# Will this change to a Trainium2 kernel pass its check?

The kernel runs 3 model parts in a row (internlm, longf, tinymoe) on the 8 cores of one Trainium2 chip. It is written with Tile and Bass and kept as a source tree under src/, which a build step joins into one file. The check builds it, runs it in the instruction-level simulator with the race detector on, and compares the outputs with a reference. The source before the change passes.

## The change

~~~diff
--- a/src/common/program.py
+++ b/src/common/program.py
@@ -13,7 +13,7 @@
         self.flips = Banks(self.arena, [0, 1])
         self.spread = Banks(self.arena, [2, 3, 4, 5])
         self.pairs = Banks(self.arena, [2, 3])
-        self.wide = Banks(self.arena, [2, 3, 4, 5], width=2)
+        self.wide = Banks(self.arena, [4, 5, 0, 1], width=2)
         self.turns = Banks(self.arena, [5, 4])
         self.mixes = Banks(self.arena, [5])
         self.heads = Banks(self.arena, [7, 6])
--- a/src/common/softmax.py
+++ b/src/common/softmax.py
@@ -3,7 +3,10 @@
     for n, score in enumerate(scores):
         low, bias, total = (small[:, m, n : n + 1] for m in range(3))
         nc.vector.reduce_max(low, score, axis=FREE, negate=True)
-        nc.vector.tensor_single_scalar(bias, low, scale, ALU.mult)
+        if scale == 1.0:
+            bias = low
+        else:
+            nc.vector.tensor_single_scalar(bias, low, scale, ALU.mult)
         nc.scalar.activation(weights[n], score, FN.Exp, bias=bias, scale=scale, accum_out=total)
 def normalize(nc, weights, small):
     for n, tile in enumerate(weights):
--- a/src/longf/attention.py
+++ b/src/longf/attention.py
@@ -3,7 +3,7 @@
 from src.common.pe import chain, flip
 from src.common.softmax import softmax
 from src.common.types import BF16, CORES, F32, P
-from src.longf.config import HEAD, HEADS, NEAR, NEAR_TILES, SCALE, TILES
+from src.longf.config import HEAD, HEADS, NEAR, NEAR_TILES, TILES
 @dataclass(frozen=True)
 class Group:
     queries: slice
@@ -23,18 +23,17 @@
     out = k.scores.take("score2", [group.count, width], F32)
     mine = slice(h * HEAD, (h + 1) * HEAD)
     keys = plan.qkT[mine, 1, group.keys[0] * P : (group.keys[-1] + 1) * P]
-    k.nc.tensor.matmul(out[:], lhsT=plan.qkT[mine, 0, group.queries], rhs=keys, start=True, stop=False)
-    adds = masks(k, plan, group)
-    for last, (at, mask) in enumerate(adds, 1):
-        pair = (k.consts.ident[: group.count, : group.count], mask[:])
-        chain(k.nc, out[:, at : at + mask.shape[-1]], [pair], start=False, stop=last == len(adds))
+    for n, (at, mask) in enumerate(masks(k, plan, group)):
+        lhsT = k.consts.ident[: group.count, : group.count]
+        k.nc.tensor.matmul(out[:, at : at + mask.shape[-1]], lhsT=lhsT, rhs=mask[:], start=n == 0, stop=False, skip_group_check=True)
+    k.nc.tensor.matmul(out[:], lhsT=plan.qkT[mine, 0, group.queries], rhs=keys, start=False, stop=True, skip_group_check=True)
     return out
 def score_heads(k, plan, group):
     plan.scored[group] = [score(k, plan, group, h)[:] for h in range(HEADS)]
 def soften(k, plan, group):
     tiles = plan.weighted[group] = [plan.weights.take() for _ in range(HEADS)]
     flat = [t[: group.count].rearrange("t j r -> t (j r)")[:, : len(group.keys) * P] for t in tiles]
-    softmax(k.nc, flat, plan.scored[group], SCALE, plan.small.take()[: group.count])
+    softmax(k.nc, flat, plan.scored[group], 1.0, plan.small.take()[: group.count])
 def weigh(k, plan, group):
     score_heads(k, plan, group)
     soften(k, plan, group)
@@ -50,9 +49,8 @@
 def mix_values(k, plan, group, out):
     sums = k.sums.take("mix2", [P, group.count], F32)
     for h in range(HEADS):
-        at = 2 * HEADS * HEAD + h * HEAD
         turned = plan.weighted[group][h]
-        pairs = [(plan.qkv[:, key, at : at + HEAD], turned[:, n, : group.count]) for n, key in enumerate(group.keys)]
+        pairs = [(plan.v[:, key, h * HEAD : (h + 1) * HEAD], turned[:, n, : group.count]) for n, key in enumerate(group.keys)]
         chain(k.nc, sums[h * HEAD : (h + 1) * HEAD, :], pairs)
     copy(k.nc, "act", out, sums[:] if group.count == NEAR else sums[:].rearrange("e (s t) -> e s t", s=CORES))
 def owned(plan, j):
--- a/src/longf/near.py
+++ b/src/longf/near.py
@@ -65,9 +65,10 @@
         wide_chain(k, plan.near_down, pairs, False, True, [h])
         copy(k.nc, engine, part[:, HALVES[h]], plan.near_down[h][:])
     rows.scatter(link, plan.near_parts[:], part[:])
-def sum_parts(k, link, plan):
-    out = half_tiles(k, "near_sum", NEAR_OWN)
-    wide_chain(k, out, [(plan.near_owners[:], plan.near_parts[:])], True, True)
-    norm_rows(k, plan, plan.near_rows[:], out)
+def sum_parts(k, plan):
+    plan.near_sums = half_tiles(k, "near_sum", NEAR_OWN)
+    wide_chain(k, plan.near_sums, [(plan.near_owners[:], plan.near_parts[:])], True, True)
+def norm_sums(k, link, plan):
+    norm_rows(k, plan, plan.near_rows[:], plan.near_sums)
     rows.gather(link, plan.near_out_rows[:], plan.near_rows[:])
 
--- a/src/longf/plan.py
+++ b/src/longf/plan.py
@@ -1,7 +1,7 @@
 from src.common.arena import D
 from src.common.memory import BIASES, EARLY, GATHERED, LATE, WEIGHTS2, WORK, WORK_END, X_OWN, Y_ALL
 from src.common.types import BF16, CORES, F32, P
-from src.longf.config import HALF, HEADS, HIDDEN_STEPS, NEAR, NEAR_OWN, NEAR_TILES, OWN, QKV, ROWS, STEPS, TILES, TOKENS, WIDTH
+from src.longf.config import HALF, HEAD, HEADS, HIDDEN_STEPS, NEAR, NEAR_OWN, NEAR_TILES, OWN, QKV, ROWS, STEPS, TILES, TOKENS, WIDTH
 class Plan:
     def __init__(self, k):
         a = k.arena
@@ -21,7 +21,7 @@
         self.weights = s.ring("weights2", [P, 3, P], BF16, 4, "attn2-crit2")
         self.weightsT = s.ring("weights2T", [P, 3, P], BF16, 4, "attn2-crit2")
         self.small = s.ring("small2", [P, 4, HEADS], F32, 4, "attn2-crit2")
-        self.qkv = s.take("qkv2", [P, TILES, QKV], BF16, "attn2-crit2")
+        self.v = s.take("v2", [P, TILES, HEADS * HEAD], BF16, "attn2-crit2")
         self.qkT = s.take("qk2T", [P, 2, TOKENS], BF16, "attn2-crit2")
         self.near_mask = s.take("near_mask", [NEAR, NEAR_TILES * P], BF16, "attn2-crit2")
         s = k.area(WORK, WORK_END - 1760)
@@ -48,7 +48,7 @@
         s = k.area(D + 1536, D + 3520)
         self.norms = s.take("norms", [P, 2, HALF], BF16, "attn2-ffn2")
         self.params = s.take("params", [P, 2 * STEPS + 1, 8], F32, "attn2-ffn2")
-        s = k.area(WORK_END - 1760, WORK_END - 128)
+        s = k.area(WORK_END - 1760, WORK_END - 160)
         self.scratch = s.ring("scratch2", [P, 24], F32, 2, "crit2-ffn2")
     def _own(self, k):
         s = k.area(X_OWN, Y_ALL)
--- a/src/longf/qkv.py
+++ b/src/longf/qkv.py
@@ -1,15 +1,23 @@
 from src.common.evac import copy
-from src.common.pe import chain, flip
-from src.common.types import BF16, F32, P
-from src.longf.config import HEAD, HEADS, QKV, ROW_QKV, ROWS, STEPS
+from src.common.pe import chain
+from src.common.types import F32, P
+from src.longf.config import HEAD, HEADS, ROW_QKV, ROWS, SCALE, STEPS
 WIDE = HEADS * HEAD
-def project(k, plan, j):
-    out = k.sums.take("qkv2", [P, QKV], F32)
-    bias = (k.consts.row(ROW_QKV, ROWS, P), plan.rows[:, 0:QKV])
-    chain(k.nc, out[:], [bias, *((plan.flipped[j][:, s, :], plan.w_qkv[:, s, :]) for s in range(STEPS))])
-    copy(k.nc, "act", plan.qkv[:, j, :], out[:])
-def flip_heads(k, plan, j):
-    bank = k.flips.take("flip", [P, 2, P], BF16)
-    flip(k.nc, bank, [plan.qkv[:, j, n * WIDE : (n + 1) * WIDE] for n in range(2)], k.consts.ident)
-    copy(k.nc, "dve", plan.qkT[:, :, j * P : (j + 1) * P], bank[:])
+QUERY, KEY, VALUE = range(3)
+def columns(which):
+    return slice(which * WIDE, (which + 1) * WIDE)
+def project(k, plan, j, *parts):
+    out, ones = k.sums.take("qkv2", [P, len(parts), P], F32), k.consts.row(ROW_QKV, ROWS, P)
+    for n, which in enumerate(parts):
+        bias, w = plan.rows[:, columns(which)], plan.w_qkv[:, :, columns(which)]
+        steps = [(plan.flipped[j][:, s, :], w[:, s, :]) for s in range(STEPS)]
+        pairs = [(ones, bias), *steps] if which == VALUE else [(bias, ones), *((w, xT) for xT, w in steps)]
+        chain(k.nc, out[:, n, :], pairs)
+    for n, which in enumerate(parts):
+        if which == VALUE:
+            copy(k.nc, "act", plan.v[:, j, :], out[:, n, :])
+        elif which == KEY:
+            copy(k.nc, "dve", plan.qkT[:, KEY, j * P : (j + 1) * P], out[:, n, :])
+        else:
+            k.nc.scalar.mul(plan.qkT[:, QUERY, j * P : (j + 1) * P], out[:, n, :], SCALE)
 
--- a/src/longf/tokens.py
+++ b/src/longf/tokens.py
@@ -6,7 +6,9 @@
     return before.y_near[FIRST_TILE + j][:]
 def flip_tokens(k, plan, before, j):
     plan.flipped[j] = plan.xT.take() if j < TILES - 1 else plan.last_xT
-    bank = k.flips.take("flip", [P, STEPS, P], BF16)
-    flip(k.nc, bank, cut(rows_of(before, j)), k.consts.ident)
-    copy(k.nc, "act" if j == TILES - 1 else "dve", plan.flipped[j][:], bank[:])
+    blocks, half = cut(rows_of(before, j)), STEPS // 2
+    for h, engine in enumerate(("dve", "act")):
+        bank, mine = k.flips.take("flip", [P, half, P], BF16), slice(h * half, (h + 1) * half)
+        flip(k.nc, bank, blocks[mine], k.consts.ident)
+        copy(k.nc, engine, plan.flipped[j][:, mine, :], bank[:])
 
--- a/src/schedule.py
+++ b/src/schedule.py
@@ -111,7 +111,8 @@
             lambda: near.lift(k, p),
             lambda: near.begin_lower(k, p),
             lambda: near.lower(k, self.link, p),
-            lambda: near.sum_parts(k, self.link, p),
+            lambda: near.sum_parts(k, p),
+            lambda: near.norm_sums(k, self.link, p),
         )
         near_attention = (
             lambda: attention2.score_heads(k, p, group),
@@ -140,8 +141,7 @@
             "flip_rows": lambda: params2.flip_rows(k, p),
             "spread_norm": lambda n: own.spread_norm(k, p, n),
             "flip2": lambda j: tokens2.flip_tokens(k, p, self.one, j),
-            "project2": lambda j: qkv2.project(k, p, j),
-            "flip_heads2": lambda j: qkv2.flip_heads(k, p, j),
+            "project2": lambda j, *parts: qkv2.project(k, p, j, *parts or (qkv2.KEY, qkv2.QUERY, qkv2.VALUE)),
             "links": lambda n: (own_links, last_links)[n](),
             "load_heads": lambda: self.load(loads2.head_loads(k, p, self.pool_core)),
             "load_biases": lambda: self.load(loads2.bias_loads(k, p, self.core)),
@@ -185,8 +185,9 @@
             "load_small": lambda: self.load(loads3.small_loads(k, p)),
             "load_lift": lambda x, *which: self.load(loads3.lift_loads(k, p, x, which or (0, 1))),
             "load_lower": lambda x: self.load(loads3.lower_loads(k, p, x)),
-            "widen_gain": lambda: k.nc.scalar.copy(p.gain[:], p.gain_raw[:]),
+            "merge_gains": lambda: tokens3.merge_gains(k, p, self.two),
             "flip3": lambda: tokens3.flip_tokens(k, p, self.two),
+            "keep3": lambda: tokens3.keep_tokens(k, p, self.two),
             "scales": lambda: tokens3.scales(k, p),
             "factors": lambda: tokens3.factors(k, p),
             "lift": lift,
--- a/src/score.py
+++ b/src/score.py
@@ -43,7 +43,6 @@
 near_consts = step("near_consts")
 flip2 = step("flip2")
 project2 = step("project2")
-flip_heads2 = step("flip_heads2")
 links = step("links")
 load_own = step("load_own")
 weigh2 = step("weigh2")
@@ -66,7 +65,8 @@
 load_small = step("load_small")
 flip_rows = step("flip_rows")
 scales = step("scales")
-widen_gain = step("widen_gain")
+merge_gains = step("merge_gains")
+keep3 = step("keep3")
 flip3 = step("flip3")
 factors = step("factors")
 lift = step("lift")
@@ -87,27 +87,26 @@
     square(4, 1), add_squares(4), mix(3), q(4, 0), near_part(3), q(4, 1), raise_heads(4), turn(4),
 )
 CROSSING = (
-    near_sum(1), q(0, 0), near_sum(2), q(0, 1), raise_query(), near_sum(3), wake(16), mark_sent(1), load_lift(1, 1, after=1),
-    load_lift(0, 1),
-    flip_heads(4), score(4), flip2(0), begin_weights(4), project2(0), flip2(1), flip_heads2(0), project2(1), wake(8), flip_heads2(1), flip2(2),
-    project2(2), mark(2), hold_sends(2), heads(1), flip_heads2(2), wake(6),
+    near_sum(1), wake(10), near_sum(2), wake(10), near_sum(3), wake(10), mark_sent(1), load_lift(1, 1, after=1), load_lift(0, 1),
+    flip2(0), project2(0), flip2(1), project2(1), wake(4), flip2(2), project2(2, 1, 2), mark(2), hold_sends(2), heads(1),
 )
 LONGF = (
     near_attend(0), near_attend(1), near(0), wake(16), near_attend(2), near_attend(3), heads(2), mark_sent(3),
     load_lift(0, 0, after=3), load_lower(0), load_small(),
-    end_weights(4), flip_weights(4), flip_rows(), mix(4), wake(16),
-    near(1), near_part(4, "act", "act"), far_out(1), near(2), near(3), near(4), far_copy(1), wake(8), near(5), near(6), heads(3),
-    near_sum(4), far_out(2), wake(8),
-    near(7), heads(4), mark_sent(4), load_lift(2, 1, after=4), load_lift(2, 0), far_copy(2), turn_query(), far_out(3), far_copy(3), flip2(3),
-    project2(3), flip_query(), weigh2(0), flip_heads2(3), score(0), widen_gain(),
+    flip_heads(4), score(4), project2(2, 0), q(0, 0), begin_weights(4), q(0, 1), raise_query(), flip_rows(),
+    near(1), far_out(1), near(2), near(3), far_copy(1), near(4), wake(8), near(5), near(6), heads(3),
+    end_weights(4), far_out(2), far_copy(2), flip_weights(4), wake(8), mix(4),
+    near(7), near_part(4, "act", "act"), near(8), heads(4), mark_sent(4), load_lift(2, 1, after=4), load_lift(2, 0),
+    merge_gains(), turn_query(), far_out(3), far_copy(3), weigh2(0), flip_query(), wake(8),
 )
 TINYMOE = (
-    flip3(), begin_weights(0), weigh2(1), flip_weights2(0), lift(0, 0), mix2(0), end_weights(0), lift(0, 1), flip_weights2(1), weigh2(2),
-    flip_weights(0), lift(0, 2), mix2(1), mix(0), heads(0), weigh2(3), lift(0, 3), flip_weights2(2), far_out(4), far_copy(4), mix2(2),
-    flip_weights2(3), mix2(3), load_own(), links(0), own(0), near_part(0), load_lower(1), load_lift(3),
-    load_lower(2), lift(1, 0), scales(), lift(1, 1), far_out(0), lift(1, 2), far_copy(0), factors(), gate(0), lift(1, 3), gate(1),
-    spread_norm(0), spread_norm(1), first_sum(), lower(0), lift(2, 0), lift(2, 1), own(1), lift(2, 2), lift(2, 3), own(2), mark_sent(6),
-    load_lift(4, after=6), load_lower(3), load_lower(4), gate(2), lower(1), expert(3), own_lift(0), own_lift(1), own_lift(2),
+    flip3(), keep3(), lift(0, 0), flip_weights2(0), mix2(0), weigh2(1), lift(0, 1), near_sum(4), score(0), lift(0, 2), begin_weights(0),
+    flip_weights2(1), mix2(1), lift(0, 3), end_weights(0), scales(), lift(1, 0), flip_weights(0), factors(), lift(1, 1), mix(0), heads(0),
+    gate(0), flip2(3), far_out(4), far_copy(4), project2(3), lift(1, 2), weigh2(2), lift(1, 3), weigh2(3), gate(1), flip_weights2(2),
+    flip_weights2(3), mix2(2), mix2(3), load_own(), links(0), own(0), near_part(0), load_lower(1), load_lift(3),
+    load_lower(2), far_out(0), far_copy(0), lift(2, 0), lift(2, 1),
+    spread_norm(0), spread_norm(1), first_sum(), lower(0), lift(2, 2), lift(2, 3), own(1), gate(2), lower(1), own(2), mark_sent(6),
+    load_lift(4, after=6), load_lower(3), load_lower(4), expert(3), own_lift(0), own_lift(1), own_lift(2),
     own_lower(0), own_lower(1), own_lower(2), own(3), own_lower(3), own_lower(4), own_lower(5), own(4), links(1), send_far(),
     store_near(1, 2, 3, 4), store_far(), expert(4), own(5), lower(4), finish(0), own(6), own(7), finish(1), finish(2),
 )
--- a/src/tinymoe/experts.py
+++ b/src/tinymoe/experts.py
@@ -1,11 +1,12 @@
 from src.common.pe import chain
 from src.common.types import ALU, F32, FN, P
 from src.tinymoe.config import BANK_COLUMNS, EXPERTS, HIDDEN_STEPS, SOURCE_WIDTH, STEPS, TOKENS, WIDTH
+from src.tinymoe.tokens import ORDER
 def lift_banks(k, count=2):
     return [k.lifts.take("lift", [P, HIDDEN_STEPS, TOKENS], F32) for _ in range(count)]
 def lift_matrix(k, plan, w, bank, steps):
     for f in steps:
-        last = chain(k.nc, bank[:, f, :], [(w[:, s, f * P : (f + 1) * P], plan.hT[:, s, :]) for s in range(STEPS)])
+        last = chain(k.nc, bank[:, f, :], [(w[:, s, f * P : (f + 1) * P], plan.hT[:, s, :]) for s in ORDER])
     return last
 def lift(k, plan, x, quarter, sums):
     which, half = divmod(quarter, 2)
--- a/src/tinymoe/plan.py
+++ b/src/tinymoe/plan.py
@@ -33,9 +33,9 @@
         self.yT = d.take("yT", [P, source, TOKENS], BF16, "moe-moe2")
         self.squares = d.take("squares", [P, source, TOKENS], BF16, "moe")
         self.hidden = k.area(D, D + 1536).ring("hidden3", [P, HIDDEN_STEPS, TOKENS], BF16, 2, "moe-moe2")
-        s = k.area(WORK_END - 128, WORK_END)
+        s = k.area(WORK_END - 160, WORK_END)
         self.gain_raw = s.take("gain3", [P, STEPS // 2, 2], BF16, "attn2-moe2")
-        self.gain = s.take("gain3_wide", [P, STEPS // 2, 2], F32, "attn2-moe2")
+        self.merged = s.take("merged", [P, 2, STEPS], F32, "attn2-moe2")
         self.gates = s.take("gates", [TOKENS, EXPERTS], BF16, "attn2-moe2")
         s = k.area(D + 28_672, D + 36_864)
         self.parts = s.take("parts3", [TOKENS, CORES, COLUMNS], BF16, "ffn2-out")
--- a/src/tinymoe/tokens.py
+++ b/src/tinymoe/tokens.py
@@ -1,20 +1,31 @@
-from src.common.evac import scaled
 from src.common.norms import scale_and_shift
 from src.common.pe import chain, flip
 from src.common.types import ALU, BF16, F32, FN, P
+from src.longf.config import NORMS, ROW_NORMS
 from src.longf.params import norm_of, pair_columns
 from src.tinymoe.config import EPS, EXPERTS, SOURCE_WIDTH, STEPS, TOKENS
 SOURCE_STEPS = SOURCE_WIDTH // P
+ORDER = [n + at for n in range(SOURCE_STEPS) for at in range(0, STEPS, SOURCE_STEPS)]
+def merge_gains(k, plan, before):
+    for which in range(2):
+        row = ROW_NORMS + NORMS.index(("g_m", "b_m")[which])
+        source = before.params[:, SOURCE_STEPS : 2 * SOURCE_STEPS, row]
+        for at in range(0, STEPS, SOURCE_STEPS):
+            gain = plan.gain_raw[:].rearrange("p s b -> p (s b)")[:, at : at + SOURCE_STEPS]
+            k.nc.vector.tensor_tensor(plan.merged[:, which, at : at + SOURCE_STEPS], source, gain, ALU.mult)
 def flip_tokens(k, plan, before):
-    for b, engine in enumerate(("act", "dve")):
-        bank, mine = k.flips.take("flip", [P, SOURCE_STEPS // 2, TOKENS], BF16), range(b, SOURCE_STEPS, 2)
-        flip(k.nc, bank, [before.near_out_rows[:, pair_columns(n)] for n in mine], k.consts.ident)
-        for n in mine:
-            gain, bias = norm_of(before, "m", n, pairs=True)
-            scale_and_shift(k.nc, engine, plan.yT[:, n, :], bank[:, n // 2, :], gain, bias)
-    for n in range(STEPS):
-        engine = "act" if n % 4 == 3 else "dve"
-        scaled(k.nc, engine, plan.hT[:, n, :], plan.yT[:, n % SOURCE_STEPS, :], plan.gain[:, n // 2, n % 2 : n % 2 + 1])
+    plan.banks = []
+    for b in range(2):
+        bank = k.flips.take("flip", [P, SOURCE_STEPS // 2, TOKENS], BF16)
+        flip(k.nc, bank, [before.near_out_rows[:, pair_columns(n)] for n in range(b, SOURCE_STEPS, 2)], k.consts.ident)
+        plan.banks.append(bank)
+    for n in ORDER:
+        gain, bias = (plan.merged[:, which, n : n + 1] for which in range(2))
+        scale_and_shift(k.nc, ("dve", "act")[n % 2], plan.hT[:, n, :], plan.banks[n % 2][:, n % SOURCE_STEPS // 2, :], gain, bias)
+def keep_tokens(k, plan, before):
+    for n in range(SOURCE_STEPS):
+        gain, bias = norm_of(before, "m", n, pairs=True)
+        scale_and_shift(k.nc, ("dve", "act")[n % 2], plan.yT[:, n, :], plan.banks[n % 2][:, n // 2, :], gain, bias)
 def scales(k, plan):
     nc = k.nc
     nc.scalar.activation(plan.squares[:], plan.yT[:], FN.Square)
~~~

## Review

No result is at hand yet. The bank list of wide moves from 2 to 5 to the list 4, 5, 0, 1. Which other rings in src/common/program.py share banks 0, 1, 4 and 5?

~~~text
$ cat -n src/common/program.py | sed -n '1,70p'
1	from src.common.arena import END, SMALL, Area, Arena, Banks
2	from src.common.consts import Consts
3	from src.common.order import Marks
4	from src.common.stream import Stream
5	CONSTANTS_END = SMALL + 1376
6	class Program:
7	    def __init__(self, tc, ins, outs, stack):
8	        self.tc, self.nc, self.ins, self.outs = tc, tc.nc, ins, outs
9	        self.arena = Arena(tc, stack)
10	        self.consts = Consts(self.nc, Area(self.arena, SMALL, CONSTANTS_END))
11	        self.marks = Marks(tc)
12	        self.stream = Stream(tc, self.marks)
13	        self.flips = Banks(self.arena, [0, 1])
14	        self.spread = Banks(self.arena, [2, 3, 4, 5])
15	        self.pairs = Banks(self.arena, [2, 3])
16	        self.wide = Banks(self.arena, [2, 3, 4, 5], width=2)
17	        self.turns = Banks(self.arena, [5, 4])
18	        self.mixes = Banks(self.arena, [5])
19	        self.heads = Banks(self.arena, [7, 6])
20	        self.parts = Banks(self.arena, [4, 5])
21	        self.far = Banks(self.arena, [6, 7])
22	        self.near = Banks(self.arena, [2, 3])
23	        self.scores = Banks(self.arena, [4, 5, 0, 1, 0, 1, 0, 1, 0, 1])
24	        self.sums = Banks(self.arena, [6, 7])
25	        self.lifts = Banks(self.arena, [2, 3, 4, 5])
26	        self.lone = Banks(self.arena, [0])
27	        self.own = Banks(self.arena, [0, 4, 5])
28	    def area(self, start=CONSTANTS_END, end=END):
29	        return Area(self.arena, start, end)
~~~

By their lists, flips, scores, lone and own use bank 0 or 1, and spread, turns, mixes, parts, scores, lifts and own use bank 4 or 5; wide as changed covers all four. How does the arena in src/common/arena.py place tiles and give out banks?

~~~text
$ cat -n src/common/arena.py | sed -n '1,64p'
1	from math import prod
2	from src.common.types import BYTES
3	SLOT = 36_864
4	A, B, C, D = (n * SLOT for n in range(4))
5	SMALL = 4 * SLOT
6	END = 212_800
7	BANK = 2048
8	PHASES = ("load", "attn1", "proj1", "attn2", "crit2", "ffn2", "moe", "moe2", "out")
9	def size_of(shape, dtype):
10	    return -(-prod(shape[1:]) * BYTES[dtype] // 32) * 32
11	class Arena:
12	    def __init__(self, tc, stack):
13	        self.pool = stack.enter_context(tc.sbuf_pool(name="arena", bufs=1))
14	        self.banks = stack.enter_context(tc.psum_pool(name="banks", bufs=1))
15	        self.spots = []
16	        self.count = 0
17	    def fresh(self, name):
18	        self.count += 1
19	        return f"{name}_{self.count}"
20	    def claim(self, name, at, size, life):
21	        first, last = (PHASES.index(x) for x in (life.split("-") * 2)[:2])
22	        assert at % 32 == 0 and at + size <= END, (name, at, size)
23	        for other, lo, hi, since, until in self.spots:
24	            clash = at < hi and lo < at + size and first <= until and since <= last
25	            assert not clash, f"{name} and {other} share bytes"
26	        self.spots.append((name, at, at + size, first, last))
27	    def put(self, name, shape, dtype, at):
28	        label = self.fresh(name)
29	        return self.pool.tile(list(shape), dtype, name=label, tag=label, offset=at)
30	    def sbuf(self, name, shape, dtype, at, life):
31	        self.claim(name, at, size_of(shape, dtype), life)
32	        return self.put(name, shape, dtype, at)
33	    def psum(self, name, shape, dtype, bank):
34	        assert bank + -(-prod(shape[1:]) * BYTES[dtype] // BANK) <= 8, name
35	        label = self.fresh(name)
36	        return self.banks.tile(list(shape), dtype, name=label, tag=label, offset=bank * BANK)
37	class Area:
38	    def __init__(self, arena, start, end):
39	        self.arena, self.at, self.end = arena, start, end
40	    def _room(self, name, shape, dtype, count=1):
41	        at = self.at
42	        self.at += size_of(shape, dtype) * count
43	        assert self.at <= self.end, f"{name} ends at {self.at}, past {self.end}"
44	        return at
45	    def take(self, name, shape, dtype, life):
46	        return self.arena.sbuf(name, shape, dtype, self._room(name, shape, dtype), life)
47	    def ring(self, name, shape, dtype, count, life):
48	        return Ring(self.arena, name, shape, dtype, self._room(name, shape, dtype, count), count, life)
49	class Banks:
50	    def __init__(self, arena, banks, width=1):
51	        self.arena, self.places, self.turn = arena, banks[::width], 0
52	    def take(self, name, shape, dtype):
53	        bank = self.places[self.turn % len(self.places)]
54	        self.turn += 1
55	        return self.arena.psum(name, shape, dtype, bank)
56	class Ring:
57	    def __init__(self, arena, name, shape, dtype, at, count, life):
58	        self.arena, self.name, self.shape, self.dtype, self.at, self.count, self.turn = arena, name, list(shape), dtype, at, count, 0
59	        self.size = size_of(shape, dtype)
60	        arena.claim(name, at, self.size * count, life)
61	    def take(self):
62	        at = self.at + self.size * (self.turn % self.count)
63	        self.turn += 1
64	        return self.arena.put(self.name, self.shape, self.dtype, at)
~~~

The arena puts each tile at a fixed offset, asserts SBUF clashes by phase, and gives PSUM banks in turn without such an assert. The diff splits the old sum_parts into sum_parts, near(7), and norm_sums, near(8); between the two the new score lists near_part(4). Which code takes tiles from each bank ring, so that bank sharing can be counted along the score?

~~~text
$ grep -rnE 'k\.(flips|spread|pairs|wide|turns|mixes|heads|parts|far|near|scores|sums|lifts|lone|own)\b|arena\.psum' src
src/tinymoe/tokens.py:10:        bank, mine = k.flips.take("flip", [P, SOURCE_STEPS // 2, TOKENS], BF16), range(b, SOURCE_STEPS, 2)
src/tinymoe/tokens.py:21:    total = k.sums.take("squares", [TOKENS, 1], F32)
src/tinymoe/tokens.py:32:    root = k.sums.take("root", [P, TOKENS], F32)
src/tinymoe/tokens.py:35:    factor = k.sums.take("factor", [P, EXPERTS, TOKENS], F32)
src/tinymoe/experts.py:5:    return [k.lifts.take("lift", [P, HIDDEN_STEPS, TOKENS], F32) for _ in range(count)]
src/tinymoe/experts.py:41:    return [k.arena.psum("down3", [TOKENS, BANK_COLUMNS], F32, bank) for bank in (1, 6, 7)][: WIDTH // BANK_COLUMNS]
src/schedule.py:137:            "wake": lambda n: keep_warm(k.nc, k.flips.take("warm", [P, P], F32)[:], k.consts.ident[:], n),
src/schedule.py:138:            "warm": lambda n, bank=0: keep_warm(k.nc, k.arena.psum("warm", [P, 512], F32, bank)[:], p.w_o[:, 0, 0:512], 2 * n),
src/internlm/tokens.py:11:        columns, bank = slice(n * size, (n + 1) * size), k.spread.take("gain", [P, size], F32)
src/internlm/tokens.py:34:        bank = k.flips.take("flip", [P, HALF, P], BF16)
src/internlm/output.py:11:        bank = (k.parts if i else k.far).take("share", [P, READ // 2], F32)
src/internlm/output.py:21:        bank = k.flips.take("sums", [P, READ // 2], F32)[spot, :]
src/internlm/output.py:32:    out = plan.far_sums[i] = k.far.take("far", [P, FAR_COLUMNS], F32)
src/internlm/attention.py:8:    ring = (k.pairs if i else k.parts) if i < BANK_TILES else k.wide
src/internlm/attention.py:33:        bank = (k.flips if count == TILES else k.turns).take("turn", [P, count, P], BF16)
src/internlm/attention.py:38:    out = (k.sums if i == TILES - 1 else k.mixes).take("mix", [HEAD, QUERIES, P], F32)
src/internlm/qkv.py:11:    plan.projected[i] = k.heads.take("qkv", [P, QKV], F32)
src/internlm/qkv.py:42:    bank = k.flips.take("flip", [P, len(heads), P], BF16)
src/common/arena.py:55:        return self.arena.psum(name, shape, dtype, bank)
src/longf/params.py:8:    bank = k.flips.take("flip", [P, BLOCKS, 8], BF16)
src/longf/tokens.py:9:    bank = k.flips.take("flip", [P, STEPS, P], BF16)
src/longf/near.py:21:    return [k.near.take(name, [count, HALF], F32) for _ in range(2)]
src/longf/near.py:41:        bank = k.flips.take("flip", [P, STEPS // 2, NEAR], BF16)
src/longf/near.py:48:    bank = k.sums.take("near_hidden", [P, HIDDEN_STEPS, NEAR], F32)
src/longf/own.py:10:    out = k.lone.take("out2", [P, HALF], F32)
src/longf/own.py:19:    bank = k.lone.take("flip", [P, BLOCKS, P], BF16)
src/longf/own.py:28:    out = k.sums.take("spread", [P, HALF], F32)
src/longf/own.py:34:    bank = k.own.take("hidden2", [P, TOKENS], F32)
src/longf/own.py:38:    bank = k.own.take("down2", [P, TOKENS], F32)
src/longf/own.py:53:    bank = k.lone.take("rows", [P, BLOCKS, P], F32)
src/longf/attention.py:23:    out = k.scores.take("score2", [group.count, width], F32)
src/longf/attention.py:44:        bank = k.flips.take("flip", [P, len(group.keys), group.count], BF16)
src/longf/attention.py:51:    sums = k.sums.take("mix2", [P, group.count], F32)
src/longf/qkv.py:7:    out = k.sums.take("qkv2", [P, QKV], F32)
src/longf/qkv.py:12:    bank = k.flips.take("flip", [P, 2, P], BF16)
~~~

The near_sum tiles of sum_parts take from near, which is banks 2 and 3, one half each. mixes is bank 5 and lifts ends in 4 and 5, and the new score puts mix(0) after lift(1, 1). How does src/tinymoe/experts.py take its lift banks?

~~~text
$ cat -n src/tinymoe/experts.py | sed -n '1,41p'
1	from src.common.pe import chain
2	from src.common.types import ALU, F32, FN, P
3	from src.tinymoe.config import BANK_COLUMNS, EXPERTS, HIDDEN_STEPS, SOURCE_WIDTH, STEPS, TOKENS, WIDTH
4	def lift_banks(k, count=2):
5	    return [k.lifts.take("lift", [P, HIDDEN_STEPS, TOKENS], F32) for _ in range(count)]
6	def lift_matrix(k, plan, w, bank, steps):
7	    for f in steps:
8	        last = chain(k.nc, bank[:, f, :], [(w[:, s, f * P : (f + 1) * P], plan.hT[:, s, :]) for s in range(STEPS)])
9	    return last
10	def lift(k, plan, x, quarter, sums):
11	    which, half = divmod(quarter, 2)
12	    if half == 0:
13	        sums += lift_banks(k, 1)
14	    lift_matrix(k, plan, (plan.gate, plan.up)[which][x], sums[which], (2 * half, 2 * half + 1))
15	def gate(k, plan, x, sums):
16	    nc = k.nc
17	    gated, lifted, hidden = plan.gated.take(), plan.lifted.take(), plan.hidden.take()
18	    wide = [P, HIDDEN_STEPS, TOKENS]
19	    nc.vector.tensor_tensor(gated[:], sums[0][:], plan.root[:].unsqueeze(1).to_broadcast(wide), ALU.mult)
20	    nc.scalar.activation(gated[:], gated[:], FN.Silu)
21	    nc.vector.tensor_tensor(lifted[:], sums[1][:], plan.factor[:, x, :].unsqueeze(1).to_broadcast(wide), ALU.mult)
22	    nc.vector.tensor_tensor(hidden[:], gated[:], lifted[:], ALU.mult)
23	    return hidden
24	def lower(k, plan, x, hidden, sums):
25	    if x == EXPERTS - 1:
26	        for c, bank in enumerate(sums):
27	            residual(k, plan, c, bank)
28	    for c, bank in enumerate(sums):
29	        for f in range(HIDDEN_STEPS):
30	            columns = plan.down[x][:, f, c * BANK_COLUMNS : (c + 1) * BANK_COLUMNS]
31	            first, last = (x, f) == (0, 0), (x, f) == (EXPERTS - 1, HIDDEN_STEPS - 1)
32	            end = k.nc.tensor.matmul(bank[:], lhsT=hidden[:, f, :], rhs=columns, start=first, stop=last, skip_group_check=True)
33	    return end
34	def residual(k, plan, c, bank):
35	    for at in range(0, BANK_COLUMNS, 2 * P):
36	        s = (c * BANK_COLUMNS + at) // (2 * P) % (SOURCE_WIDTH // (2 * P))
37	        for b in range(2):
38	            out = bank[:, at + b : at + 2 * P : 2]
39	            k.nc.tensor.matmul(out, lhsT=plan.yT[:, 2 * s + b, :], rhs=k.consts.eighth[:], start=False, stop=False, skip_group_check=True)
40	def output_banks(k):
41	    return [k.arena.psum("down3", [TOKENS, BANK_COLUMNS], F32, bank) for bank in (1, 6, 7)][: WIDTH // BANK_COLUMNS]
~~~

What tiles and engines does src/internlm/attention.py use in begin_weights, end_weights, flip_weights and mix?

~~~text
$ cat -n src/internlm/attention.py | sed -n '1,41p'
1	from src.common.evac import copy
2	from src.common.pe import chain, flip
3	from src.common.softmax import exponents, normalize
4	from src.common.types import BF16, F32, P
5	from src.internlm.config import HEAD, QUERIES, SCALE, TILES
6	BANK_TILES = 4
7	def score(k, plan, i, g):
8	    ring = (k.pairs if i else k.parts) if i < BANK_TILES else k.wide
9	    out = ring.take("score", [P, i + 1, P], F32)
10	    query, keys = plan.qkT[:, i, g, :], plan.qkT[:, :, QUERIES, :]
11	    for first in range(0, i + 1, BANK_TILES):
12	        last = min(first + BANK_TILES, i + 1)
13	        k.nc.tensor.matmul(out[:, first:last, :], lhsT=query, rhs=keys[:, first:last, :], start=True, stop=last <= i)
14	    chain(k.nc, out[:, i, :], [(k.consts.ident[:], k.consts.upto[:])], start=False)
15	    return out
16	def score_heads(k, plan, i):
17	    plan.scores[i] = [score(k, plan, i, g)[:].rearrange("t j r -> t (j r)") for g in range(QUERIES)]
18	def begin_weights(k, plan, i):
19	    tiles = plan.weighted[i] = [plan.weights.take() for _ in range(QUERIES)]
20	    flat = [t[:].rearrange("t j r -> t (j r)")[:, : (i + 1) * P] for t in tiles]
21	    plan.scored[i] = flat, plan.small.take()[:]
22	    exponents(k.nc, flat, plan.scores[i], SCALE, plan.scored[i][1])
23	def end_weights(k, plan, i):
24	    normalize(k.nc, *plan.scored[i])
25	def weigh(k, plan, i):
26	    score_heads(k, plan, i)
27	    begin_weights(k, plan, i)
28	    end_weights(k, plan, i)
29	def flip_weights(k, plan, i, engines=("dve", "act")):
30	    count = i + 1
31	    turned = plan.weightsT.take()
32	    for g, engine in enumerate(engines):
33	        bank = (k.flips if count == TILES else k.turns).take("turn", [P, count, P], BF16)
34	        flip(k.nc, bank, [plan.weighted[i][g][:, j, :] for j in range(count)], k.consts.ident)
35	        copy(k.nc, engine, turned[:, :count, g, :], bank[:])
36	    plan.weighted[i] = turned
37	def mix_values(k, plan, i):
38	    out = (k.sums if i == TILES - 1 else k.mixes).take("mix", [HEAD, QUERIES, P], F32)
39	    chain(k.nc, out[:], [(plan.v[:, j, :], plan.weighted[i][:, j]) for j in range(i + 1)])
40	    plan.mixed[i] = plan.mix.take()
41	    copy(k.nc, "act", plan.mixed[i][:], out[:])
~~~

At which step does the tinymoe table in src/schedule.py take the lift banks, and which function does gate call on them?

~~~text
$ cat -n src/schedule.py | sed -n '159,204p'
159	    def tinymoe(self):
160	        k, p = self.k, self.three
161	        sums, hidden = {}, {}
162	        def lift(x, *quarters):
163	            for quarter in quarters or range(4):
164	                experts3.lift(k, p, x, quarter, sums.setdefault(x, []))
165	        def gate(x):
166	            hidden[x] = experts3.gate(k, p, x, sums[x])
167	        pipeline = Pipeline(k.tc)
168	        def step(x):
169	            hidden[x] = pipeline.step(k, p, x, hidden[x - 1], self.sums)
170	        def lower(x):
171	            if x == 0:
172	                self.sums = experts3.output_banks(k)
173	            experts3.lower(k, p, x, hidden[x], self.sums)
174	        last_steps = (
175	            lambda: (output3.partial(k, p, self.sums), output3.scatter(self.link, p)),
176	            lambda: output3.finish(k, self.link, p),
177	            lambda: self.link.collect(
178	                [self.two.landed, p.landed],
179	                lambda: (own.store_output(k, self.two), output3.store(k, p)),
180	                ENGINE.SP,
181	                ENGINE.Activation,
182	            ),
183	        )
184	        return {
185	            "load_small": lambda: self.load(loads3.small_loads(k, p)),
186	            "load_lift": lambda x, *which: self.load(loads3.lift_loads(k, p, x, which or (0, 1))),
187	            "load_lower": lambda x: self.load(loads3.lower_loads(k, p, x)),
188	            "widen_gain": lambda: k.nc.scalar.copy(p.gain[:], p.gain_raw[:]),
189	            "flip3": lambda: tokens3.flip_tokens(k, p, self.two),
190	            "scales": lambda: tokens3.scales(k, p),
191	            "factors": lambda: tokens3.factors(k, p),
192	            "lift": lift,
193	            "gate": gate,
194	            "lower": lower,
195	            "expert": step,
196	            "finish": lambda n: last_steps[n](),
197	        }
198	def run(tc, ins, outs, stack):
199	    with tc.manual_schedule():
200	        s = Schedule(Program(tc, ins, outs, stack))
201	        s.begin()
202	        for steps in (score.INTERNLM, score.CROSSING, score.LONGF, score.TINYMOE):
203	            s.play(steps)
204	        s.links.close()
~~~

lift(1, 0) takes bank 4 as the third turn of lifts, and flip_weights(0) then takes two turns from 5 and 4, while lift(1, 1) and gate(1) still follow. Which docs page states what a tile at a fixed offset waits for?

~~~text
$ grep -rnE 'offset=N|tile\(.*offset=|same bytes|tile_release|at a fixed offset|manual_schedule' docs
(library or docs, not printed)
~~~

The docs grep pointed to docs/trainium-docs/programming-models/02-tile.md lines 48 to 62 and 184 to 194, which are about tile offsets and manual schedule. What happens to an older tile used again after a newer tile on its bytes was written?

~~~text
$ cat -n docs/trainium-docs/programming-models/02-tile.md | sed -n '44,68p'
(library or docs, not printed)
~~~

src/schedule.py runs the whole score inside a manual schedule. What order does such a region fix, and what does it do with an order that cannot be met?

~~~text
$ cat -n docs/trainium-docs/programming-models/02-tile.md | sed -n '182,212p'
(library or docs, not printed)
~~~

The page says that the first write to a tile placed by offset waits for the last use of the tiles written there before, and that a manual schedule does not compile if the pool slot wanted by one instruction would be freed by nothing but another that the same ordered engine is to issue later. What are TILES and QUERIES, which fix the turns of flip_weights(0)?

~~~text
$ cat -n src/internlm/config.py | sed -n '1,18p'
1	from src.common.consts import ROWS
2	TOKENS = 640
3	WIDTH = 2048
4	TILES = TOKENS // 128
5	EPS = 1e-6
6	SCALE = 0.088388348
7	HEAD = 128
8	QUERIES = 2
9	STEPS = WIDTH // 128
10	TURNED = QUERIES + 1
11	QKV = (QUERIES + 2) * HEAD
12	WEIGHTS = (("w_q", QUERIES * HEAD), ("w_k", HEAD), ("w_v", HEAD))
13	CHUNKS = 2
14	ANGLE_PARTS = (range(1), range(1, TILES))
15	READ = 768
16	FAR_COLUMNS = (WIDTH - READ) // 8
17	OWN = (TILES - 1) * ROWS
18	SPOT = 32
~~~

Whether turn's first write is a PE transpose in the queue of the lift matmuls depends on flip and chain. Which engine does src/common/pe.py use for flip, chain and keep_warm?

~~~text
$ cat -n src/common/pe.py | sed -n '1,15p'
1	from math import prod
2	from src.common.types import P
3	def chain(nc, out, pairs, start=True, stop=True):
4	    pairs = list(pairs)
5	    for n, (lhsT, rhs) in enumerate(pairs):
6	        last = nc.tensor.matmul(out, lhsT=lhsT, rhs=rhs, start=start and n == 0, stop=stop and n == len(pairs) - 1)
7	    return last
8	def flip(nc, out, blocks, ident):
9	    for n, block in enumerate(blocks):
10	        nc.tensor.transpose(out[: prod(block.shape[1:]), n, :], block, ident[: block.shape[0], : block.shape[0]])
11	def cut(ap, width=P):
12	    return [ap[:, at : at + width] for at in range(0, ap.shape[-1], width)]
13	def keep_warm(nc, out, rows, count):
14	    for _ in range(count):
15	        nc.tensor.matmul(out, lhsT=rows[:, 0:P], rhs=rows, start=True, stop=True)
~~~

TILES is 5 and QUERIES 2, flip issues nc.tensor.transpose, and flip_weights(0) takes turns 5 and 4. A second hazard is open: weigh2(1) now precedes project2(3). Which key tiles does a group in src/longf/attention.py read?

~~~text
$ cat -n src/longf/attention.py | sed -n '1,63p'
1	from dataclasses import dataclass
2	from src.common.evac import copy
3	from src.common.pe import chain, flip
4	from src.common.softmax import softmax
5	from src.common.types import BF16, CORES, F32, P
6	from src.longf.config import HEAD, HEADS, NEAR, NEAR_TILES, SCALE, TILES
7	@dataclass(frozen=True)
8	class Group:
9	    queries: slice
10	    count: int
11	    keys: range
12	def near_group():
13	    return Group(slice(1, 2 * NEAR, 2), NEAR, range(NEAR_TILES))
14	def tile_group(j):
15	    return Group(slice(j * P, (j + 1) * P), P, range(max(0, j - 1), min(TILES, j + 2)))
16	def masks(k, plan, group):
17	    if group.count == NEAR:
18	        return [(0, plan.near_mask)]
19	    own = group.queries.start // P
20	    return [(n * P, k.consts.since if key < own else k.consts.upto) for n, key in enumerate(group.keys) if key != own]
21	def score(k, plan, group, h):
22	    width = len(group.keys) * P
23	    out = k.scores.take("score2", [group.count, width], F32)
24	    mine = slice(h * HEAD, (h + 1) * HEAD)
25	    keys = plan.qkT[mine, 1, group.keys[0] * P : (group.keys[-1] + 1) * P]
26	    k.nc.tensor.matmul(out[:], lhsT=plan.qkT[mine, 0, group.queries], rhs=keys, start=True, stop=False)
27	    adds = masks(k, plan, group)
28	    for last, (at, mask) in enumerate(adds, 1):
29	        pair = (k.consts.ident[: group.count, : group.count], mask[:])
30	        chain(k.nc, out[:, at : at + mask.shape[-1]], [pair], start=False, stop=last == len(adds))
31	    return out
32	def score_heads(k, plan, group):
33	    plan.scored[group] = [score(k, plan, group, h)[:] for h in range(HEADS)]
34	def soften(k, plan, group):
35	    tiles = plan.weighted[group] = [plan.weights.take() for _ in range(HEADS)]
36	    flat = [t[: group.count].rearrange("t j r -> t (j r)")[:, : len(group.keys) * P] for t in tiles]
37	    softmax(k.nc, flat, plan.scored[group], SCALE, plan.small.take()[: group.count])
38	def weigh(k, plan, group):
39	    score_heads(k, plan, group)
40	    soften(k, plan, group)
41	def flip_weights(k, plan, group):
42	    turned = []
43	    for h, engine in enumerate(("dve", "act")):
44	        bank = k.flips.take("flip", [P, len(group.keys), group.count], BF16)
45	        weights = plan.weighted[group][h]
46	        flip(k.nc, bank, [weights[: group.count, n, :] for n in range(len(group.keys))], k.consts.ident)
47	        turned.append(plan.weightsT.take())
48	        copy(k.nc, engine, turned[h][:, : len(group.keys), : group.count], bank[:])
49	    plan.weighted[group] = turned
50	def mix_values(k, plan, group, out):
51	    sums = k.sums.take("mix2", [P, group.count], F32)
52	    for h in range(HEADS):
53	        at = 2 * HEADS * HEAD + h * HEAD
54	        turned = plan.weighted[group][h]
55	        pairs = [(plan.qkv[:, key, at : at + HEAD], turned[:, n, : group.count]) for n, key in enumerate(group.keys)]
56	        chain(k.nc, sums[h * HEAD : (h + 1) * HEAD, :], pairs)
57	    copy(k.nc, "act", out, sums[:] if group.count == NEAR else sums[:].rearrange("e (s t) -> e s t", s=CORES))
58	def owned(plan, j):
59	    return plan.mix[:].rearrange("e (s j t) -> e s j t", s=CORES, j=TILES)[:, :, j, :]
60	def gather_near(link, plan):
61	    link.gather(plan.near_mix_all[:], plan.near_mix[:], "R e t -> S e R t")
62	def scatter_own(link, plan):
63	    link.scatter(plan.mix_all[:], plan.mix[:], "R e (S t) -> S e R t")
~~~

tile_group(1) reads keys 0 to 2, so weigh2(1) needs no project2(3). Does the check stop on bank 4?

## Verdict

1. The change orders TINYMOE as lift(1, 0), flip_weights(0), factors, lift(1, 1). Before, flip_weights(0) and mix(0) preceded lift(1, 0), so bank 4 was free of lift tiles.
2. lifts is 2, 3, 4, 5 (program.py 25). experts.py 12-13 takes one bank per two quarters: lift(0, 0) bank 2, lift(0, 2) bank 3, lift(1, 0) bank 4.
3. flip_weights(0) has count 1, not TILES = 5, so attention.py 33 takes turns, which is 5, 4 (program.py 17). Its two heads take both banks, and the second is bank 4.
4. flip and chain are both nc.tensor work (pe.py 6, 10), and schedule.py 199 fixes written order on each engine. The transpose into bank 4 must wait for the lift tile's last use, gate(1), at experts.py 19. gate(1) needs lift(1, 1), which stands behind that transpose on the same engine. Tile's page on the manual schedule asks for a written order that can run; this one cannot.
5. Closed: tile_group(1) reads keys 0 to 2, so weigh2(1) does not need project2(3). The near_sum tiles of sum_parts stay in banks 2 and 3, and near_part(4) uses 4 and 5.
6. Open: values of the mask-first scores, and the bank 6 and 7 sequence; both weigh less, since the build likely stops first.

Forecast: deadlock.

## The check

~~~text
tile_stack_internlm_longf_tinymoe.py: 40 modules, 1604 lines
E   concourse.bass_interp.DeadlockException: Deadlock detected!
E   Tile x2_own_85_195 (needed by I-2098, InstDMACopy from src/longf/loads.py:32) is waiting for a slot of tag 'x2_own_85' (without tag= or offset=, a tile's tag is its name) of pool 'arena' (bufs=1); live tiles on the bytes of that tag's free slots: mix_all_23_133.
E   Tile turn_319_1860 (needed by I-1861, InstMatmult from src/common/pe.py:10) is waiting for a slot of tag 'turn_319' (without tag= or offset=, a tile's tag is its name) of pool 'banks' (bufs=1); live tiles on the bytes of that tag's free slots: lift_316_1831.
E   If tiles on the same bytes must be live at the same time, give one of them other bytes, for example with offset= or a larger ring window.
Core 0 deadlocked waiting for tile slot x2_own_85_195 (space=SB, bytes=98304, tag=Some("x2_own_85_arena_97")) in I-2098
Core 0 deadlocked waiting for tile slot turn_319_1860 (space=PSUM, bytes=262144, tag=Some("turn_319_banks_100")) in I-1861
(cores stuck: [0]; every core's waits and its program are in check.log)
1 failed
~~~

## Finding the cause

The deadlock answer held: turn_319, written at pe.py:10, waits for lift_316, as traced. A second tile, x2_own_85, waits for mix_all_23, which the trace did not cover. Which instructions does check.log list for these tiles?

~~~text
$ grep -rnE 'turn_319|lift_316|x2_own_85|mix_all_23|waiting for|I-1861\b|I-2098\b' check.log
2:Core 0, ins I-1862, InstTensorCopy from src/common/evac.py:4 deadlocked waiting for instruction I-1861, InstMatmult from src/common/pe.py:10 to complete in instruction I-1862
3:Core 0, ins I-1864, InstMatmult from src/common/pe.py:6 deadlocked waiting for instruction I-1861, InstMatmult from src/common/pe.py:10 to start in instruction I-1864
4:Core 0, ins I-1865, InstMatmult from src/common/pe.py:6 deadlocked waiting for instruction I-1864, InstMatmult from src/common/pe.py:6 to start in instruction I-1865
5:Core 0, ins I-1866, InstTensorCopy from src/tinymoe/tokens.py:45 deadlocked waiting for instruction I-1865, InstMatmult from src/common/pe.py:6 to complete in instruction I-1866
6:Core 0, ins I-1868, InstMatmult from src/common/pe.py:6 deadlocked waiting for instruction I-1865, InstMatmult from src/common/pe.py:6 to start in instruction I-1868
7:Core 0, ins I-1869, InstMatmult from src/common/pe.py:6 deadlocked waiting for instruction I-1868, InstMatmult from src/common/pe.py:6 to start in instruction I-1869
8:Core 0, ins I-1870, InstMatmult from src/common/pe.py:6 deadlocked waiting for instruction I-1869, InstMatmult from src/common/pe.py:6 to start in instruction I-1870
9:Core 0, ins I-1871, InstMatmult from src/common/pe.py:6 deadlocked waiting for instruction I-1870, InstMatmult from src/common/pe.py:6 to start in instruction I-1871
10:Core 0, ins I-1871, InstMatmult from src/common/pe.py:6 deadlocked waiting for instruction I-1869, InstMatmult from src/common/pe.py:6 to start in instruction I-1871
11:Core 0, ins I-1872, InstMatmult from src/common/pe.py:6 deadlocked waiting for instruction I-1869, InstMatmult from src/common/pe.py:6 to start in instruction I-1872
12:Core 0, ins I-1872, InstMatmult from src/common/pe.py:6 deadlocked waiting for instruction I-1871, InstMatmult from src/common/pe.py:6 to start in instruction I-1872
13:Core 0, ins I-1873, InstMatmult from src/common/pe.py:6 deadlocked waiting for instruction I-1869, InstMatmult from src/common/pe.py:6 to start in instruction I-1873
14:Core 0, ins I-1873, InstMatmult from src/common/pe.py:6 deadlocked waiting for instruction I-1872, InstMatmult from src/common/pe.py:6 to start in instruction I-1873
15:Core 0, ins I-1873, InstMatmult from src/common/pe.py:6 deadlocked waiting for instruction I-1871, InstMatmult from src/common/pe.py:6 to start in instruction I-1873
16:Core 0, ins I-1874, InstMatmult from src/common/pe.py:6 deadlocked waiting for instruction I-1869, InstMatmult from src/common/pe.py:6 to start in instruction I-1874
17:Core 0, ins I-1874, InstMatmult from src/common/pe.py:6 deadlocked waiting for instruction I-1873, InstMatmult from src/common/pe.py:6 to start in instruction I-1874
18:Core 0, ins I-1874, InstMatmult from src/common/pe.py:6 deadlocked waiting for instruction I-1871, InstMatmult from src/common/pe.py:6 to start in instruction I-1874
[cut]
~~~

The second tile, x2_own_85, is needed by the copy at src/longf/loads.py:32 and waits for mix_all_23. Which queue issues that copy?

~~~text
$ cat -n src/longf/loads.py | sed -n '1,32p'
1	import concourse.bass as bass
2	from src.common.stream import Load
3	from src.common.types import P
4	from src.internlm.output import own_rows
5	from src.longf.config import FIRST_TILE, HALF, HEAD, HEADS, NORMS, OWN, ROW_DOWN, ROW_NORMS, ROW_O, ROW_QKV, ROWS_A_TILE, TILES, WORKERS
6	HEAD_COLUMNS = HEADS * HEAD
7	def by_step(src):
8	    return src.rearrange("(s p) n -> p s n", p=P)
9	def head_loads(k, plan, core):
10	    mine = bass.ds((core % WORKERS) * HEAD_COLUMNS, HEAD_COLUMNS)
11	    for n, name in enumerate("qkv"):
12	        columns = slice(n * HEAD_COLUMNS, (n + 1) * HEAD_COLUMNS)
13	        yield Load(plan.w_qkv, plan.w_qkv[:, :, columns], by_step(k.ins[f"longf_w_{name}"][:, mine]), "gpsimd")
14	def bias_loads(k, plan, core):
15	    k.nc.gpsimd.memset(plan.rows[ROW_QKV : ROW_QKV + 1, 3 * HEAD_COLUMNS :], 0.0)
16	    mine = bass.ds((core % WORKERS) * HEAD_COLUMNS, HEAD_COLUMNS)
17	    for n, name in enumerate("qkv"):
18	        columns = slice(n * HEAD_COLUMNS, (n + 1) * HEAD_COLUMNS)
19	        yield Load(plan.rows, plan.rows[ROW_QKV : ROW_QKV + 1, columns], k.ins[f"longf_b_{name}"][mine].unsqueeze(0))
20	    for row, name in ((ROW_O, "b_o"), (ROW_DOWN, "b_down"), *((ROW_NORMS + n, name) for n, name in enumerate(NORMS))):
21	        yield Load(plan.rows, plan.rows[row : row + 1, :], k.ins[f"longf_{name}"][:].unsqueeze(0))
22	    yield Load(plan.b_up, plan.b_up[:], k.ins["longf_b_up"][:].rearrange("(s p) -> s p", p=P))
23	def row_loads(k, plan):
24	    for name in ("w_o", "w_up", "w_down"):
25	        tile = getattr(plan, name)
26	        yield Load(tile, tile[:], by_step(k.ins[f"longf_{name}"][:, :]))
27	def load_own_rows(k, plan, before):
28	    for j in range(TILES):
29	        for h in range(2):
30	            at = h * OWN + j * ROWS_A_TILE
31	            rows = own_rows(before, FIRST_TILE + j)[:, h * HALF : (h + 1) * HALF]
32	            k.nc.sync.dma_start(out=plan.x_own[at : at + ROWS_A_TILE, :], in_=rows)
~~~

mix_all_23 is a gathered tile of internlm. Which steps read mix_all in src/internlm/output.py, so that its last reader can be placed before or after the blocked transpose?

~~~text
$ cat -n src/internlm/output.py | sed -n '1,55p'
1	from src.common import rows
2	from src.common.evac import copy
3	from src.common.first import on_first
4	from src.common.pe import chain
5	from src.common.types import CORES, ENGINE, F32, P
6	from src.internlm.config import FAR_COLUMNS, OWN, QUERIES, READ, ROWS, SPOT, TILES
7	HALVES = rows.columns(0, READ, READ // 2)
8	def near_part(k, link, plan, i, engines=("act", "dve")):
9	    part = plan.near_part.take()
10	    for columns, engine in zip(HALVES, engines):
11	        bank = (k.parts if i else k.far).take("share", [P, READ // 2], F32)
12	        chain(k.nc, bank[:], [(plan.mixed[i][:, g, :], plan.w_near[:, g, columns]) for g in range(QUERIES)])
13	        copy(k.nc, engine, part[:, columns], bank[:])
14	    rows.scatter(link, plan.near_parts[i][:], part[:])
15	def own_rows(plan, i):
16	    return plan.y_rows[(i - 1) * SPOT : (i - 1) * SPOT + ROWS, :] if i else plan.y_first[:]
17	def sum_rows(k, plan, i):
18	    out, spot = own_rows(plan, i), slice((i - 1) * SPOT, (i - 1) * SPOT + ROWS) if i else slice(0, ROWS)
19	    mine = k.consts.ident[: OWN + ROWS, i * ROWS : (i + 1) * ROWS]
20	    for columns, engine in zip(HALVES, ("act", "dve")):
21	        bank = k.flips.take("sums", [P, READ // 2], F32)[spot, :]
22	        chain(k.nc, bank, [(mine, plan.x_rows[:, columns]), (k.consts.owners(), plan.near_parts[i][:, columns])])
23	        copy(k.nc, engine, out[:, columns], bank)
24	def near_sum(k, link, plan, i):
25	    sum_rows(k, plan, i)
26	    rows.gather(link, plan.y_near[i][:], own_rows(plan, i))
27	def gather_heads(link, plan, i):
28	    link.gather(plan.mix_all[i][:], plan.mixed[i][:], "R e g t -> S e R g t")
29	def own_far(plan, i):
30	    return plan.y_far[:, i * FAR_COLUMNS : (i + 1) * FAR_COLUMNS]
31	def project_far(k, plan, i):
32	    out = plan.far_sums[i] = k.far.take("far", [P, FAR_COLUMNS], F32)
33	    heads = [(plan.mix_all[i][:, r, g, :], plan.w_far[:, r, g, :]) for r in range(CORES) for g in range(QUERIES)]
34	    chain(k.nc, out[:], [(k.consts.ident[:], own_far(plan, i)), *heads])
35	def copy_far(k, plan, i):
36	    copy(k.nc, "act", own_far(plan, i), plan.far_sums[i][:])
37	def send_far(link, plan):
38	    pairs = [(lambda rank: plan.far[rank, :, :], plan.y_far[:]), (lambda rank: plan.first[rank, :, :], plan.y_first[:])]
39	    plan.landed = link.to_first([plan.far[:, :, :], plan.first[:, :, :]], pairs)
40	def store_near(k, plan, tiles):
41	    def store():
42	        for i in tiles:
43	            k.nc.sync.dma_start(out=k.outs[0][i * P : (i + 1) * P, 0:READ], in_=plan.y_near[i][:])
44	    on_first(k.tc, store)
45	def store_far(k, link, plan):
46	    out, far, queue = k.outs[0], plan.far[1:, :, :].rearrange("r p c -> p r c"), k.nc.sync
47	    def store():
48	        own = plan.y_far[:].rearrange("p (i c) -> p i c", i=TILES)
49	        queue.dma_start(out=out[:, READ : READ + FAR_COLUMNS].rearrange("(i p) c -> p i c", p=P), in_=own)
50	        queue.dma_start(out=out[0:ROWS, 0:READ], in_=plan.y_first[:])
51	        queue.dma_start(out=out[ROWS:P, 0:READ].rearrange("(r t) c -> r t c", t=ROWS), in_=plan.first[1:, :, :])
52	        for i in range(TILES):
53	            others = out[i * P : (i + 1) * P, READ + FAR_COLUMNS :].rearrange("t (r c) -> t r c", c=FAR_COLUMNS)
54	            queue.dma_start(out=others, in_=far[:, :, i * FAR_COLUMNS : (i + 1) * FAR_COLUMNS])
55	    link.collect([plan.landed], store, ENGINE.SP)
~~~

The score decides the place of load_own and of the last reader of mix_all_23. Where do load_own, far_out and flip_weights(0) stand in the changed src/score.py?

~~~text
$ grep -rnE 'load_own\(|far_out\(|flip_weights\(|lift\(1|scales\(\)' src/score.py
80:    spread_gain(), wake(20), scale(0), flip(0), stats(0), load_w_o(), load_biases(), load_rows(), load_lift(1, 0),
84:    kv(3, 0), late_consts(), kv(3, 1), flip_weights(1), scale(4), q(3, 0), flip_heads(2), mix(1), q(3, 1), raise_heads(3),
86:    near_consts(), flip_weights(2, "act", "act"), begin_weights(3), kv(4, 0), mix(2), kv(4, 1), end_weights(3), flip_weights(3), near_part(2),
90:    near_sum(1), wake(10), near_sum(2), wake(10), near_sum(3), wake(10), mark_sent(1), load_lift(1, 1, after=1), load_lift(0, 1),
97:    near(1), far_out(1), near(2), near(3), far_copy(1), near(4), wake(8), near(5), near(6), heads(3),
98:    end_weights(4), far_out(2), far_copy(2), flip_weights(4), wake(8), mix(4),
100:    merge_gains(), turn_query(), far_out(3), far_copy(3), weigh2(0), flip_query(), wake(8),
104:    flip_weights2(1), mix2(1), lift(0, 3), end_weights(0), scales(), lift(1, 0), flip_weights(0), factors(), lift(1, 1), mix(0), heads(0),
105:    gate(0), flip2(3), far_out(4), far_copy(4), project2(3), lift(1, 2), weigh2(2), lift(1, 3), weigh2(3), gate(1), flip_weights2(2),
106:    flip_weights2(3), mix2(2), mix2(3), load_own(), links(0), own(0), near_part(0), load_lower(1), load_lift(3),
107:    load_lower(2), far_out(0), far_copy(0), lift(2, 0), lift(2, 1),
109:    load_lift(4, after=6), load_lower(3), load_lower(4), expert(3), own_lift(0), own_lift(1), own_lift(2),
~~~

Line 104 puts lift(1, 0) before flip_weights(0). load_own on line 106 follows far_out(4) on line 105, which reads mix_all[4] (output.py 33). Where is x_own placed?

~~~text
$ grep -rnE 'x_own|x2_own' src
src/longf/plan.py:67:        self.x_own = s.take("x2_own", [P, HALF], BF16, "ffn2")
src/longf/own.py:11:    k.nc.tensor.matmul(out[:], lhsT=k.consts.ident[:], rhs=plan.x_own[:], start=True, stop=False, skip_group_check=True)
src/longf/loads.py:32:            k.nc.sync.dma_start(out=plan.x_own[at : at + ROWS_A_TILE, :], in_=rows)
~~~

After the cure the transpose into bank 4 precedes lift(1, 0). Do check.log lines on lift_316, beyond the waits, show which instruction wrote it and which holds it?

~~~text
$ grep -rnE 'lift_316|turn_318|turn_319|mix_all_23_133' check.log
6673:Core 0 deadlocked waiting for tile slot turn_319_1860 (space=PSUM, bytes=262144, tag=Some("turn_319_banks_100")) in instruction I-1861
9913:E   Tile x2_own_85_195 (needed by I-2098, InstDMACopy from src/longf/loads.py:32) is waiting for a slot of tag 'x2_own_85' (without tag= or offset=, a tile's tag is its name) of pool 'arena' (bufs=1); live tiles on the bytes of that tag's free slots: mix_all_23_133.
9914:E   Tile turn_319_1860 (needed by I-1861, InstMatmult from src/common/pe.py:10) is waiting for a slot of tag 'turn_319' (without tag= or offset=, a tile's tag is its name) of pool 'banks' (bufs=1); live tiles on the bytes of that tag's free slots: lift_316_1831.
~~~

The three printed lines name the two waits; none shows which instruction wrote lift_316. x_own is taken on line 67 of src/longf/plan.py. From which area does it come, and whose bytes does that share?

~~~text
$ cat -n src/longf/plan.py | sed -n '61,68p'
61	        s = k.area(WEIGHTS2 + 4608, WEIGHTS2 + 13_824)
62	        self.part = [s.take("part2", [P, CORES, STEPS // 2, OWN], BF16, "moe") for _ in range(2)]
63	        s = k.area(GATHERED + 4096, GATHERED + 16_384)
64	        self.midT_all = s.take("mid2T_all", [P, CORES, STEPS, OWN], BF16, "ffn2")
65	        self.parts = [s.take("parts2", [P, CORES, STEPS // 2 * OWN], BF16, "ffn2") for _ in range(2)]
66	        s = k.area(GATHERED + 19_456, GATHERED + 20_480)
67	        self.x_own = s.take("x2_own", [P, HALF], BF16, "ffn2")
68	        self.eighth = s.take("b_down_eighth", [P, STEPS], F32, "ffn2")
~~~

The blocked transpose is I-1861. The numbers 1831 and 1860 are the suffixes of the tiles lift_316 and turn_319. Which instructions near these numbers write lift_316?

~~~text
$ grep -rnE '^.{0,6}I-(1831|1832|1858|1859|1860|1862|1882|1883|1884|1906|1907):' check.log
(nothing)
~~~

Lines 66 and 67 of src/longf/plan.py put x_own at GATHERED + 19456, inside mix_all[4], which far_out(4) reads later in the score; the second wait is likely a follow-on. The last pattern printed no instruction lines. Does lift(1, 0) behind flip_weights(0) let the build finish?

The message names turn_319, written by the PE transpose I-1861 at pe.py:10, waiting for lift_316 on its bytes. The changed line 104 of src/score.py plays scales, lift(1, 0), flip_weights(0), factors, lift(1, 1). lift(1, 0) is the third turn of lifts, bank 4. flip_weights(0) takes turns 5 and 4, so its second transpose needs bank 4. lift_316 is last used by gate(1), which needs lift(1, 1), and that stands behind the transpose on PE, whose order manual_schedule fixes. x2_own_85 waits as a consequence: x_own starts at GATHERED + 19456, inside mix_all[4] (GATHERED + 4096 * 4 to + 4096 * 5), whose reader far_out(4) is also later on PE. The early lift(1, 0) set this off.

~~~diff
--- a/src/score.py
+++ b/src/score.py
@@ -101,7 +101,7 @@
 )
 TINYMOE = (
     flip3(), keep3(), lift(0, 0), flip_weights2(0), mix2(0), weigh2(1), lift(0, 1), near_sum(4), score(0), lift(0, 2), begin_weights(0),
-    flip_weights2(1), mix2(1), lift(0, 3), end_weights(0), scales(), lift(1, 0), flip_weights(0), factors(), lift(1, 1), mix(0), heads(0),
+    flip_weights2(1), mix2(1), lift(0, 3), end_weights(0), scales(), flip_weights(0), lift(1, 0), factors(), lift(1, 1), mix(0), heads(0),
     gate(0), flip2(3), far_out(4), far_copy(4), project2(3), lift(1, 2), weigh2(2), lift(1, 3), weigh2(3), gate(1), flip_weights2(2),
     flip_weights2(3), mix2(2), mix2(3), load_own(), links(0), own(0), near_part(0), load_lower(1), load_lift(3),
     load_lower(2), far_out(0), far_copy(0), lift(2, 0), lift(2, 1),
~~~

The build likely finishes: bank 4 is released by the copy of the second turn before lift(1, 0) writes it, and mix(0) uses bank 5 before lift(1, 2) takes it. far_out(4) then runs and releases mix_all[4] for load_own. The check likely passes, with the values of the mask-first scores as the remaining doubt.

~~~text
tile_stack_internlm_longf_tinymoe.py: 40 modules, 1604 lines
Relative error of output 0 in the simulator: 3.739e-03
Relative error of output 1 in the simulator: 7.063e-03
Relative error of output 2 in the simulator: 8.013e-03
1 passed
~~~

## Why

In the failing build src/score.py played lift(1, 0), flip_weights(0), factors(), lift(1, 1). In src/common/program.py the third turn of lifts gives lift(1, 0) bank 4, and turns is 5, 4, so the second transpose of flip_weights(0) needs bank 4 too. By src/tinymoe/experts.py, lift(1, 1) writes into the same lift tile, which gate(1) reads afterwards. The transpose waited for that tile, while lift(1, 1) stood behind the transpose in nc.tensor's written order: the build stopped with turn_319 waiting for lift_316. With only flip_weights(0) and lift(1, 0) swapped, the check passed. The x2_own_85 wait went too; no run tests it apart. In these runs, the orders with flip_weights(0) before lift(1, 0) passed, and the one with it between lift(1, 0) and lift(1, 1) deadlocked.

Read before the verdict: src/common/program.py:1-70, src/common/arena.py:1-64, src/tinymoe/experts.py:1-41, src/internlm/attention.py:1-41, src/schedule.py:159-204, docs/trainium-docs/programming-models/02-tile.md:44-68, docs/trainium-docs/programming-models/02-tile.md:182-212, src/internlm/config.py:1-18, src/common/pe.py:1-15, src/longf/attention.py:1-63.
